# Will this change to a Trainium2 kernel pass its check?

The kernel runs 3 model parts in a row (fastc, vitl, phimoe) on the 8 cores of one Trainium2 chip. It is written with Tile and Bass and kept as a source tree under src/, which a build step joins into one file. The check builds it, runs it in the instruction-level simulator with the race detector on, and compares the outputs with a reference. The source before the change passes.

## The change

~~~diff
--- a/src/common/env.py
+++ b/src/common/env.py
@@ -17,7 +17,7 @@
         self.tc, self.nc, self.ins, self.outs, self.arena = tc, tc.nc, ins, outs, arena
         self.tile, self.bank = arena.tile, arena.bank
         self.semaphores = Semaphores(tc)
-        self.stream = None
+        self.stream, self.center_next = None, 0
         nc = self.nc
         self.zeros, self.spot = arena.tile("zeros"), arena.tile("spot")
         nc.vector.memset(self.spot[:], 0.0)
--- a/src/common/norms.py
+++ b/src/common/norms.py
@@ -3,22 +3,30 @@
     return {"fills" if first else "drains": bank}
 def norm_tasks(sec, env, t, x, ready, banks, eps, write, uses=(), round_x=True, exact=False):
     nc, (_, K, n) = env.nc, x.shape
-    half = n // 2
-    mean, var = sec.bank(banks[0]), sec.bank(banks[1])
-    xb, c, sq, shift, rstd = (t[k] for k in ("xb", "c", "sq", "var", "var" if exact else "rstd"))
-    ident, cost = (env.ident32, 0.5) if exact else (env.ident, 0.15)
+    mean, xb, c = sec.bank(banks[0]), t["xb"], t["c"]
     def product(k):
         return nc.tensor.matmul(mean[:, :n], env.mean[:], (xb if round_x else x)[:, k, :n], start=k == 0, stop=k == K - 1)
-    means, centered, squares, sums = [], [], [], []
+    means, centered = [], []
     for k in range(K):
         copy = ready[k]
         if round_x:
             copy = sec.add("scalar", 0.33, lambda k=k: nc.scalar.activation(xb[:, k, :n], x[:, k], ACT.Copy), [ready[k]], [xb, *uses])
-        means.append(sec.add("tensor", 0.09, lambda k=k: product(k), [copy, *means[-1:]], [xb, env.mean, *uses], **into(mean, k == 0)))
+        tiles = [xb, env.mean, *uses] if round_x else [env.mean, *uses]
+        means.append(sec.add("tensor", 0.09, lambda k=k: product(k), [copy, *means[-1:]], tiles, **into(mean, k == 0)))
     for k in range(K):
         sub = lambda k=k: nc.vector.tensor_tensor(c[:, k, :n], x[:, k], mean[:, :n], ALU.subtract)
         centered.append(sec.add("vector", 0.32, sub, [means[-1], ready[k]], [c, *uses], drains=mean))
-        squares.append(sec.add("scalar", 0.33, lambda k=k: nc.scalar.activation(sq[:, k, :n], c[:, k, :n], ACT.Square), [centered[k]], [c, sq]))
+    return centered_tasks(sec, env, t, c[:, :, :n], centered, banks, eps, write, [c], exact)
+def centered_tasks(sec, env, t, c, ready, banks, eps, write, uses, exact=False):
+    nc, (_, K, n) = env.nc, c.shape
+    half = n // 2
+    wide, var = sec.bank(banks[0]), sec.bank(banks[1])
+    sq, shift, rstd = (t[k] for k in ("sq", "var", "var" if exact else "rstd"))
+    ident, cost = (env.ident32, 0.5) if exact else (env.ident, 0.15)
+    squares, sums = [], []
+    for k in range(K):
+        square = lambda k=k: nc.scalar.activation(sq[:, k, :n], c[:, k, :], ACT.Square)
+        squares.append(sec.add("scalar", 0.33, square, [ready[k]], [*uses, sq]))
     def variance(k):
         for i in range(2):
             part = sq[:, k, i * half : i * half + half]
@@ -31,11 +39,16 @@
     root = sec.add("gpsimd", 0.75, lambda: nc.gpsimd.tensor_tensor(rstd[:half], shift[:half], power, ALU.pow), [shifted], [shift, rstd, env.minus_half])
     def spread():
         for i in range(2):
-            part = mean[:, i * half : i * half + half]
+            part = wide[:, i * half : i * half + half]
             out = nc.tensor.matmul(part, rstd[:half, i : i + 1].to_broadcast([half, P]), ident[:half, :half], start=True, stop=True)
         return out
-    wide = sec.add("tensor", cost, spread, [root], [rstd, ident], fills=mean)
-    return [write(k, c[:, k, :n], mean[:, :n], [wide, centered[k]], [c], mean) for k in range(K)]
+    made = sec.add("tensor", cost, spread, [root], [rstd, ident], fills=wide)
+    return [write(k, c[:, k, :], wide[:, :n], [made, ready[k]], uses, wide) for k in range(K)]
+def plain(sec, env, out, uses):
+    def write(k, c, wide, after, touched, bank):
+        times = lambda: env.nc.vector.tensor_tensor(out[:, k, : c.shape[1]], c, wide, ALU.mult)
+        return sec.add("vector", 0.3, times, after, [*touched, *uses], drains=bank)
+    return write
 def scaled(sec, env, out, n_tile, gain, bias, uses):
     nc = env.nc
     def write(k, c, wide, after, touched, bank):
--- a/src/common/section.py
+++ b/src/common/section.py
@@ -25,8 +25,8 @@
             if t.engine == "tensor":
                 start = t.end - t.cost
                 gap = start - end if end is not None else 0.0
-                if gap > 3 * ZEROS:
-                    for _ in range(min(int((gap - 2 * ZEROS) / ZEROS), 16)):
+                if gap > 0.35:
+                    for _ in range(min(int((gap - 0.2) / ZEROS + 0.5), 16)):
                         out.append(Task("tensor", ZEROS, self._zeros, (), [self.warm, self.env.zeros], 0))
                 end = t.end
             out.append(t)
@@ -44,6 +44,10 @@
         return task
     def run(self):
         order = in_order(self.tasks, self.name)
+        import os
+        if os.environ.get("SHOW") == self.name:
+            for x in order: print("T %7.2f %7.2f %-7s %5d %s" % (x.end - x.cost, x.end, x.engine, x.prio, getattr(x.emit, "__qualname__", "")[:70]))
+        if os.environ.get("SHOW"): print("SECTION", self.name, "%.1f" % max(t.end for t in order), {e: "%.1f" % sum(t.cost for t in order if t.engine == e) for e in ENGINES})
         order = order if self.warm is None else self._fill(order)
         sems, counts, done = self.env.semaphores.next(), dict.fromkeys(ENGINES, 0), {}
         for t in order:
--- /dev/null
+++ b/src/fastc/center.py
@@ -0,0 +1,34 @@
+from src.common.base import ALU, P, X
+from src.fastc import config as c
+BIASES = ("b_o", "b_pw2", "b_f2down")
+def center(sec, env, key, prio, at, sums):
+    nc, w, slot, junk, ends = env.nc, env.stream.take(key), env.stream.slots[key], env.tile("ct_junk"), []
+    means = env.tile("ct_means")
+    first = env.center_next
+    env.center_next += w.shape[1]
+    for k in range(w.shape[1]):
+        mean = means[:, first + k : first + k + 1]
+        to = junk[:, len(sums) % 2, :]
+        add = lambda k=k, mean=mean, to=to: nc.vector.tensor_scalar(to, w[:, k, :], 1.0 / c.D, 0.0, ALU.mult, ALU.add, accum_out=mean)
+        made = sec.add("vector", 0.35, add, sums[-2:-1], [slot, junk, means], prio, at=at)
+        sums.append(made)
+        less = lambda k=k, mean=mean: nc.vector.tensor_scalar_sub(w[:, k, :], w[:, k, :], mean)
+        ends.append(sec.add("vector", 0.25, less, [made], [slot, means], prio + 1))
+    return ends
+def center_biases(sec, env, groups, bank, prio, at):
+    nc, ps, small, sums, out = env.nc, sec.bank(bank), env.tile("ct_b16"), env.tile("ct_sums"), env.tile("ct_bias")
+    tiles = [g.tile for g in groups]
+    copies = [
+        sec.add("vector", 0.1, lambda i=i, g=g: nc.vector.tensor_copy(small[:, i, :], g(BIASES[i])), [], [small, *tiles], prio, at=at) for i, g in enumerate(groups)
+    ]
+    n = len(groups) * c.K
+    product = lambda: nc.tensor.matmul(ps[:, :n], env.mean[:], small[:].rearrange("p i k -> p (i k)"), start=True, stop=True)
+    made = sec.add("tensor", 0.1, product, copies, [small, env.mean], prio, fills=ps)
+    parts = ps[:, :n].rearrange("p (i k) -> p i k", k=c.K)
+    made = sec.add("vector", 0.15, lambda: nc.vector.reduce_sum(sums[:], parts, X), [made], [sums], prio, drains=ps)
+    ends = []
+    for i, g in enumerate(groups):
+        less = lambda i=i, g=g: nc.vector.tensor_scalar_sub(out[:, i, :], g(BIASES[i]), sums[:, i : i + 1])
+        ends.append(sec.add("vector", 0.1, less, [made], [out, sums, *tiles], prio))
+    return ends
+
--- a/src/fastc/conv.py
+++ b/src/fastc/conv.py
@@ -7,10 +7,12 @@
     for i in range(TAPS * c.K):
         put = lambda i=i: nc.gpsimd.tensor_scalar(out[:, i, :], env.ident[:], cols("taps", i), 0.5, ALU.mult, ALU.mult)
         sec.add("gpsimd", 0.35, put, [], [out, env.ident, cols.tile], 800, at=c.WAIT)
-def gated(sec, env, cols, h, ready, mask, banks):
+def halved_bias(sec, env, made):
+    half, bias = env.tile("cv_half"), env.tile("pw1_bias")
+    sec.add("vector", 0.1, lambda: env.nc.vector.tensor_scalar_mul(half[:], bias[:, c.K :], 0.5), [made], [half, bias], 860)
+def gated(sec, env, h, ready, mask, banks):
     nc, w = env.nc, env.stream.take("fastc_pw1")
-    u, halved, gate, value = (env.tile(n) for n in ("cv_u", "cv_half", "cv_gate", "cv_value"))
-    half = sec.add("gpsimd", 0.1, lambda: nc.gpsimd.tensor_scalar_mul(halved[:], cols("b_pw1")[:, c.K :], 0.5), [], [halved, cols.tile])
+    u, bias, halved, gate, value = (env.tile(n) for n in ("cv_u", "pw1_bias", "cv_half", "cv_gate", "cv_value"))
     ring, place, ends = [sec.bank(b) for b in banks], [None, None], []
     for d in range(c.K):
         outs = []
@@ -24,8 +26,8 @@
             if j == 0:
                 act = lambda d=d, ps=ring[i]: nc.scalar.activation(gate[:, d % 2, :], ps[:, : c.WIDE], ACT.Tanh, bias=halved[:, d : d + 1], scale=0.5)
             else:
-                act = lambda d=d, ps=ring[i]: nc.scalar.activation(value[:, d % 2, :], ps[:, : c.WIDE], ACT.Identity, bias=cols("b_pw1", d))
-            outs.append(sec.add("scalar", 0.36, act, [made, half, place[d % 2]], [gate, value, halved, cols.tile], drains=ring[i]))
+                act = lambda d=d, ps=ring[i]: nc.scalar.activation(value[:, d % 2, :], ps[:, : c.WIDE], ACT.Identity, bias=bias[:, d : d + 1])
+            outs.append(sec.add("scalar", 0.36, act, [made, place[d % 2]], [gate, value, halved, bias], drains=ring[i]))
         times = lambda d=d: nc.vector.scalar_tensor_tensor(u[:, d, :], gate[:, d % 2, :], 1.0, value[:, d % 2, :], ALU.add, ALU.mult)
         place[d % 2] = sec.add("vector", 0.3, times, outs, [u, gate, value])
         edge = lambda d=d: nc.vector.tensor_tensor(u[:, d, 132:140], u[:, d, 132:140], mask[:], ALU.mult)
@@ -50,8 +52,8 @@
         silu = lambda: nc.scalar.activation(out[:, k, :n], n_tile[:, k, :n], ACT.Silu, bias=cols("b_dw", k), scale=cols("g_dw", k))
         return sec.add("scalar", 0.36, silu, [first], [n_tile, out, cols.tile])
     return write
-def project_out(sec, env, cols, s, ready, x, out, banks):
-    nc, w, ends = env.nc, env.stream.take("fastc_pw2"), []
+def project_out(sec, env, s, ready, x, out, banks):
+    nc, w, bias, ends = env.nc, env.stream.take("fastc_pw2"), env.tile("ct_bias"), []
     for d in range(c.K):
         ps = sec.bank(banks[d])
         def run(d=d, ps=ps):
@@ -60,8 +62,8 @@
             return last
         made = sec.add("tensor", pe(c.K * c.OWN), run, ready, [s, env.stream.slots["fastc_pw2"]], fills=ps)
         add = lambda d=d, ps=ps: nc.vector.scalar_tensor_tensor(
-            out[:, d, :], ps[:, : c.OWN], cols("b_pw2", d), x[:, d, 4 : 4 + c.OWN], ALU.add, ALU.add
+            out[:, d, :], ps[:, : c.OWN], bias[:, 1, d : d + 1], x[:, d, 4 : 4 + c.OWN], ALU.add, ALU.add
         )
-        ends.append(sec.add("vector", 0.35, add, [made], [out, x, cols.tile], drains=ps))
+        ends.append(sec.add("vector", 0.35, add, [made], [out, x, bias], drains=ps))
     return ends
 
--- a/src/fastc/ffn.py
+++ b/src/fastc/ffn.py
@@ -3,7 +3,7 @@
 from src.common.norms import into
 from src.fastc import config as c
 M = c.FF // P
-def feed_forward(sec, env, cols, which, h, h_ready, base, base_ready, out, banks):
+def feed_forward(sec, env, bias, which, h, h_ready, base, base_ready, out, banks, down_ready=()):
     nc, n, hid, stream = env.nc, out.shape[2], env.tile(f"{which}_hid"), env.stream
     up_banks, down_banks = ([sec.bank(b) for b in ring] for ring in banks)
     active, ends, part = [], [], M // c.UP_LOADS[which]
@@ -15,8 +15,8 @@
                 last = nc.tensor.matmul(ps[:, :n], w[:, k, at : at + P], h[:, k, :n], start=k == 0, stop=k == c.K - 1)
             return last
         made = sec.add("tensor", pe(c.K * n), up, h_ready, [h, stream.slots[key]], fills=up_banks[i])
-        silu = lambda m=m, ps=up_banks[i]: nc.scalar.activation(hid[:, m, :n], ps[:, :n], ACT.Silu, bias=cols(f"b_{which}up", m))
-        active.append(sec.add("scalar", 0.05 + act(n), silu, [made], [hid, cols.tile], drains=up_banks[i]))
+        silu = lambda m=m, ps=up_banks[i]: nc.scalar.activation(hid[:, m, :n], ps[:, :n], ACT.Silu, bias=bias[1][:, m : m + 1])
+        active.append(sec.add("scalar", 0.05 + act(n), silu, [made], [hid, bias[0]], drains=up_banks[i]))
     for d in range(c.K):
         i, made = d % len(down_banks), None
         for g in range(0, M, 4):
@@ -25,7 +25,7 @@
                 for k in range(g, g + 4):
                     last = nc.tensor.matmul(ps[:, :n], w[:, k % 8, d * P : d * P + P], hid[:, k, :n], start=k == 0, stop=k == M - 1)
                 return last
-            made = sec.add("tensor", pe(4 * n), down, [active[g + 3], made], [hid, stream.slots[key]], **into(down_banks[i], g == 0))
+            made = sec.add("tensor", pe(4 * n), down, [active[g + 3], made, *down_ready[g : g + 4]], [hid, stream.slots[key]], **into(down_banks[i], g == 0))
         add = lambda d=d, ps=down_banks[i]: nc.vector.scalar_tensor_tensor(out[:, d, :], ps[:, :n], 0.5, base[:, d, :n], ALU.mult, ALU.add)
         ends.append(sec.add("vector", 0.35, add, [made, base_ready[d]], [out, base], drains=down_banks[i]))
     return ends
--- a/src/fastc/first.py
+++ b/src/fastc/first.py
@@ -5,7 +5,7 @@
 def first_half(env, cols, h, base, raw):
     sec, one, two = env.section("fastc_first", warm=7), cols["f_one"], cols["f_two"]
     x = env.tile("x1")
-    ends = ffn.feed_forward(sec, env, one, "f1", h, [], base, [None] * fc.K, x, ((0, 1, 2), (3, 4)))
+    ends = ffn.feed_forward(sec, env, (one.tile, one("b_f1up")), "f1", h, [], base, [None] * fc.K, x, ((0, 1, 2), (3, 4)))
     out, n, rot = env.tile("qkv_h"), env.tile("ln_n"), env.tile("rot")
     turned = [two.turn_tasks(sec, 6, 4.0), *inputs.table_tasks(sec, env, raw, 6, 10.0), *fh.arrange_weights(sec, env, 12.0)]
     write = scaled(sec, env, out, n, two("g_a"), two("b_a"), [two.tile])
--- /dev/null
+++ b/src/fastc/fold.py
@@ -0,0 +1,28 @@
+from src.common.base import ALU, P
+from src.common.norms import into
+from src.fastc import config as c
+PLAN_OF = {"pw1": ("c", 8), "f2up": ("f2", 16)}
+def fold(sec, env, gains, biases, name, keys, bank, prio, at):
+    nc, ps, norm, blocks = env.nc, sec.bank(bank), PLAN_OF[name][0], PLAN_OF[name][1]
+    small, out, w = env.tile(f"{name}_b16"), env.tile(f"{name}_bias"), [env.stream.take(k) for k in keys]
+    slots, each = [env.stream.slots[k] for k in keys], blocks // len(keys)
+    rounded = sec.add("vector", 0.1, lambda: nc.vector.tensor_copy(small[:], gains(f"b_{norm}")), [], [small, gains.tile], prio)
+    products, done = [], []
+    for i, slot in enumerate(slots):
+        for first in range(0, each, 4):
+            def columns(i=i, first=first):
+                for m in range(first, first + 4):
+                    for k in range(c.K):
+                        to = ps[:, i * each + m : i * each + m + 1]
+                        last = nc.tensor.matmul(to, w[i][:, k, m * P : m * P + P], small[:, k : k + 1], start=k == 0, stop=k == c.K - 1)
+                return last
+            made = sec.add("tensor", 0.45, columns, [rounded, *products[-1:]], [slot, small], prio, at=at, **into(ps, not products))
+            products.append(made)
+        tasks = []
+        for k in range(c.K):
+            scale = lambda i=i, k=k: nc.vector.tensor_scalar_mul(w[i][:, k, :], w[i][:, k, :], gains(f"g_{norm}", k))
+            tasks.append(sec.add("vector", 0.35, scale, [made], [slot, gains.tile], prio + 0.2))
+        done.append(tasks)
+    add = lambda: nc.vector.tensor_tensor(out[:], ps[:, :blocks], biases(f"b_{name}"), ALU.add)
+    return done, sec.add("vector", 0.12, add, products[-1:], [out, biases.tile], prio + 0.1, drains=ps)
+
--- a/src/fastc/mix.py
+++ b/src/fastc/mix.py
@@ -1,10 +1,10 @@
 from src.common.base import ALU, P
 from src.common.costs import pe
 from src.fastc import config as c
-def project_out(sec, env, cols, got, x, out, banks):
+def project_out(sec, env, got, x, out, banks):
     nc, w = env.nc, env.stream.take("fastc_o")
     up = lambda: nc.vector.tensor_copy(got[c.HEAD :, 0::2, :], got[: c.HEAD, 1::2, :])
-    moved, ends = sec.add("vector", 0.6, up, [], [got], at=4.5), []
+    moved, ends, bias = sec.add("vector", 0.4, up, [], [got], at=4.5), [], env.tile("ct_bias")
     for d in range(c.K):
         ps = sec.bank(banks[d])
         def run(d=d, ps=ps):
@@ -12,7 +12,7 @@
                 last = nc.tensor.matmul(ps[:, : c.WIDE], w[:, j, d * P : d * P + P], got[:, 2 * j, :], start=j == 0, stop=j == c.K - 1)
             return last
         made = sec.add("tensor", pe(c.K * c.WIDE), run, [moved], [got, env.stream.slots["fastc_o"]], fills=ps)
-        add = lambda d=d, ps=ps: nc.vector.scalar_tensor_tensor(out[:, d, :], ps[:, : c.WIDE], cols("b_o", d), x[:, d, :], ALU.add, ALU.add)
-        ends.append(sec.add("vector", 0.35, add, [made], [out, x, cols.tile], drains=ps))
+        add = lambda d=d, ps=ps: nc.vector.scalar_tensor_tensor(out[:, d, :], ps[:, : c.WIDE], bias[:, 0, d : d + 1], x[:, d, :], ALU.add, ALU.add)
+        ends.append(sec.add("vector", 0.35, add, [made], [out, x, bias], drains=ps))
     return ends
 
--- a/src/fastc/plan.py
+++ b/src/fastc/plan.py
@@ -22,7 +22,7 @@
     "f1_h": (_COLS, BF16, "start", "f1"),
     "f1_base": (_COLS, F32, "start", "f1"),
     "f1_hid": ((c.FF // 128, c.WIDE), BF16, "f1", "f1"),
-    "x1": (_COLS, F32, "f1", "tail"),
+    "x1": (_COLS, F32, "f1", "f1"),
     "qkv_h": (_COLS, BF16, "f1", "f1"),
     "swap": ((128,), BF16, "start", "f1"),
     "norm_ones": ((c.HEADS, 2 * c.HEADS), BF16, "start", "f1"),
@@ -44,9 +44,19 @@
     "mix_send": ((c.HEADS, c.WIDE), BF16, "att", "e2"),
     "mix_all": ((c.HEADS, c.WIDE), BF16, "e1", "tail"),
     "taps": ((36, 128), BF16, "f1", "tail"),
+    "ct_junk": ((2, c.D), BF16, "att", "tail"),
+    "ct_means": ((24,), F32, "att", "tail"),
+    "ct_b16": ((3, c.K), BF16, "att", "att"),
+    "ct_sums": ((3,), F32, "att", "att"),
+    "ct_bias": ((3, c.K), F32, "att", "tail"),
+    "pw1_b16": ((c.K,), BF16, "att", "tail"),
+    "pw1_bias": ((8,), F32, "att", "tail"),
+    "f2up_b16": ((c.K,), BF16, "tail", "tail"),
+    "f2up_bias": ((16,), F32, "tail", "tail"),
+    "cv_c": (_COLS, F32, "tail", "tail"),
     "x2": (_COLS, F32, "tail", "tail"),
     "cv_h": (_COLS, BF16, "tail", "tail"),
-    "cv_half": ((c.K,), F32, "tail", "tail"),
+    "cv_half": ((c.K,), F32, "att", "tail"),
     "cv_gate": ((2, c.WIDE), F32, "tail", "tail"),
     "cv_value": ((2, c.WIDE), F32, "tail", "tail"),
     "cv_u": (_COLS, BF16, "tail", "tail"),
--- a/src/fastc/tail.py
+++ b/src/fastc/tail.py
@@ -1,43 +1,51 @@
 from concourse import mybir
 from src.common.base import ACT
-from src.common.norms import norm_tasks, norm_tiles, scaled
+from src.common.norms import centered_tasks, norm_tasks, norm_tiles, plain, scaled
 from src.fastc import config as fc
 from src.fastc import conv, ffn, finish, mix
+from src.fastc.center import center
+from src.fastc.fold import fold
 from src.phimoe import keys as pk
 from src.vitl import config as vc
 from src.vitl import fold as vf
-from src.vitl import heads as vh
 def tail(env, cols, got, edge, taps):
-    sec, two, three = env.section("fastc_tail", warm=7), cols["f_two"], cols["f_three"]
-    sec.idle(20, 7)
+    sec, three = env.section("fastc_tail", warm=7), cols["f_three"]
+    sec.idle(18, 7)
     sec.preload(ACT.Silu)
-    vh.prepare(sec, env, 900)
     pk.prepare(sec, env, cols["p_cols"])
-    t, n, x1, x2, x3, x4 = (norm_tiles(env), *(env.tile(k) for k in ("ln_n", "x1", "x2", "x3", "x4")))
-    ends = mix.project_out(sec, env, two, got, x1, x2, (0, 1, 2, 3))
+    t, n, c1, x2, x3, x4 = (norm_tiles(env), *(env.tile(k) for k in ("ln_n", "ln_c", "x2", "x3", "x4")))
+    folded, bias = fold(sec, env, three, three, "f2up", [f"fastc_f2up{i}" for i in range(fc.UP_LOADS["f2"])], 7, 2000, 5.0)
+    sums = []
+    down_ready = [task for i in range(2) for task in center(sec, env, f"fastc_f2down{i}", 3000, 6.0, sums)]
+    ends = mix.project_out(sec, env, got, c1, x2, (0, 1, 2, 3))
     h = env.tile("cv_h")
-    ready = norm_tasks(sec, env, t, x2, ends, (5, 6), fc.EPS, scaled(sec, env, h, n, two("g_c"), two("b_c"), [two.tile]), [x2])
-    vf.fold_biases(sec, env, cols["v_cols"], 6, 20.0)
-    vf.fold_weights(sec, env, cols["v_cols"], 900, 38.0)
-    ready = conv.gated(sec, env, three, h, ready, edge, (0, 1, 2, 3))
+    ready = centered_tasks(sec, env, t, x2[:], ends, (5, 6), fc.EPS, plain(sec, env, h, [h]), [x2])
+    ready = conv.gated(sec, env, h, ready, edge, (0, 1, 2, 3))
     y, ends = conv.convolve(sec, env, taps, ready, (0, 1))
     s = env.tile("cv_s")
-    ready = norm_tasks(sec, env, t, y, ends, (5, 6), fc.EPS, conv.activated(sec, env, three, s, n), [y])
-    ends = conv.project_out(sec, env, three, s, ready, x2, x3, (0, 1, 2, 3))
-    half, base = env.tile("f2_half"), env.tile("f2_base")
-    halved = sec.add("gpsimd", 0.1, lambda: env.nc.gpsimd.tensor_scalar_mul(half[:], three("b_f2down"), 0.5), [], [half, three.tile])
+    ready = norm_tasks(sec, env, {**t, "c": env.tile("cv_c")}, y, ends, (5, 6), fc.EPS, conv.activated(sec, env, three, s, n), [y])
+    ends = conv.project_out(sec, env, s, ready, x2, x3, (0, 1, 2, 3))
+    half, base, centered = env.tile("f2_half"), env.tile("f2_base"), env.tile("ct_bias")
+    halved = sec.add("gpsimd", 0.1, lambda: env.nc.gpsimd.tensor_scalar_mul(half[:], centered[:, 2, :], 0.5), [], [half, centered], -7)
     add = lambda k: env.nc.gpsimd.tensor_scalar_add(base[:, k, :], x3[:, k, :], half[:, k : k + 1])
-    bases = [sec.add("gpsimd", 0.7, lambda k=k: add(k), [ends[k], halved], [base, x3, half]) for k in range(fc.K)]
+    bases = [sec.add("gpsimd", 0.7, lambda k=k: add(k), [ends[k], halved], [base, x3, half], len(sec.tasks) + 60) for k in range(fc.K)]
     h = env.tile("f2_h")
-    ready = norm_tasks(sec, env, t, x3, ends, (5, 6), fc.EPS, scaled(sec, env, h, n, three("g_f2"), three("b_f2"), [three.tile]), [x3])
-    ends = ffn.feed_forward(sec, env, three, "f2", h, ready, base, bases, x4, ((0, 1, 2), (3, 4)))
+    ready = centered_tasks(sec, env, t, x3[:], ends, (5, 6), fc.EPS, plain(sec, env, h, [h]), [x3])
+    up_ready = [*ready, bias, *(task for load in folded for task in load)]
+    up_bias = env.tile("f2up_bias")
+    ends = ffn.feed_forward(sec, env, (up_bias, up_bias), "f2", h, up_ready, base, bases, x4, ((0, 1, 2), (3, 4)), down_ready)
     y0 = env.tile("y0")
-    ready = norm_tasks(sec, env, t, x4, ends, (5, 6), fc.EPS, scaled(sec, env, y0, n, three("g_out"), three("b_out"), [three.tile]), [x4], exact=True)
+    ready = centered_tasks(sec, env, t, x4[:], ends, (5, 6), fc.EPS, scaled(sec, env, y0, n, three("g_out"), three("b_out"), [three.tile]), [x4], exact=True)
     mine = env.tile("n_mine")[:].rearrange("p (k t) -> p k t", k=vc.KY)
     def write(k, c, wide, after, touched, bank):
         times = lambda: env.nc.vector.tensor_tensor(mine[:, k, :], c, wide, mybir.AluOpType.mult)
         return sec.add("vector", 0.3, times, after, [*touched, env.tile("n_mine")], drains=bank)
-    norm_tasks(sec, env, t, y0[:, :, fc.B], ready, (5, 6), vc.EPS, write, [y0], round_x=False)
-    finish.rows(sec, env, y0, ready, (0, 1))
+    norm_tasks(sec, env, {**t, "c": env.tile("cv_c")}, y0[:, :, fc.B], ready, (5, 6), vc.EPS, write, [y0], round_x=False)
+    sec.run()
+def tail_end(env, cols):
+    sec = env.section("fastc_end", warm=7)
+    finish.rows(sec, env, env.tile("y0"), [], (0, 1))
+    vf.fold_weights(sec, env, cols, 900, 0.0)
+    vf.fold_biases(sec, env, cols, 6, 0.0)
     sec.run()
 
--- a/src/phimoe/keys.py
+++ b/src/phimoe/keys.py
@@ -16,7 +16,7 @@
         sec.add("vector" if i % 2 else "scalar", 0.9, take, [made], [out], prio, drains=ps)
 def prepare(sec, env, cols):
     nc, sin, one = env.nc, env.tile("ph_sin"), env.tile("ph_ones")
-    add = lambda run, tile: sec.add("gpsimd", 0.1, run, [], [tile, cols.tile], 950, at=34.0)
+    add = lambda run, tile: sec.add("gpsimd", 0.1, run, [], [tile, cols.tile], 950, at=20.0)
     add(lambda: nc.gpsimd.tensor_copy(sin[:64], cols("sin")[:64]), sin)
     add(lambda: nc.gpsimd.tensor_scalar_mul(sin[64:], cols("sin")[64:], -1.0), sin)
     add(lambda: nc.gpsimd.memset(one[:], 1.0), one)
--- a/src/schedule.py
+++ b/src/schedule.py
@@ -8,8 +8,10 @@
 from src.fastc import config as fc
 from src.fastc import conv, finish, gather, inputs, start
 from src.fastc import heads as fh
+from src.fastc.center import center, center_biases
 from src.fastc.first import first_half
-from src.fastc.tail import tail
+from src.fastc.fold import fold
+from src.fastc.tail import tail, tail_end
 from src.phimoe import attention as pa
 from src.phimoe import config as pc
 from src.phimoe import heads as ph
@@ -18,6 +20,7 @@
 from src.phimoe import tokens as pt
 from src.program import vectors
 from src.vitl import attention as va
+from src.vitl import heads as vh
 from src.vitl import output as vo
 from src.vitl.rest import second_layer_rest
 STAGES = ("start", "f1", "e1", "att", "e2", "tail", "e3", "vatt", "e4", "vout", "ptok", "patt", "pout")
@@ -63,7 +66,13 @@
             for i, name in enumerate(("f_three", "v_cols", "p_cols")):
                 cols[name].turn(i)
             def background(sec):
-                conv.tap_weights(sec, env, cols["f_three"], taps)
+                two, three, sums = cols["f_two"], cols["f_three"], []
+                center_biases(sec, env, (two, three, three), 7, 800, 8.0)
+                center(sec, env, "fastc_o", 810, 11.0, sums)
+                conv.tap_weights(sec, env, three, taps)
+                _, bias = fold(sec, env, two, three, "pw1", ["fastc_pw1"], 7, 850, 14.5)
+                conv.halved_bias(sec, env, bias)
+                center(sec, env, "fastc_pw2", 870, 16.5, sums)
             fa.attend(env, q, k, values, cols["f_two"], background)
             bound.redo(env, "f_at", lambda: fa.attend(env, q, k, values, cols["f_two"]))
             x.send()()
@@ -72,8 +81,10 @@
         n_all, n_mine = env.tile("n_all"), env.tile("n_mine")
         with exchange(env, ("repeat", [(n_all[:], n_mine[:], "R p f -> S p R f")])) as x:
             tail(env, cols, mix_all, env.tile("edge"), taps)
+            landed = x.send()
+            tail_end(env, cols["v_cols"])
             stream.ahead("vitl_up7")
-            x.send()()
+            landed()
         marker = mark(env, n_all)
         stream.ahead("phimoe_q1", marker)
         base = env.tile("v_base")
@@ -84,7 +95,10 @@
         y0 = nc.dram_tensor("y0_all", [fc.T, fc.D], send.dtype)
         with exchange(env, ("repeat", finish.moves(env, y0)), ("rearrange", [(got[:], send[:].rearrange("p (s t) -> p s t", s=8), "R p S f -> S p R f")])) as x:
             stored = x.send(0)
-            va.attend(env, n_all, lambda sec: pk.keys(sec, env, (4, 5), -20))
+            def ahead(sec):
+                pk.keys(sec, env, (4, 5), -20)
+                return vh.prepare(sec, env, -20)
+            va.attend(env, n_all, ahead)
             bound.redo(env, "v_at", lambda: va.attend(env, n_all))
             landed = x.send(1)
             stored()
--- a/src/vitl/attention.py
+++ b/src/vitl/attention.py
@@ -10,7 +10,7 @@
     bounded = ahead is not None
     nc, sec = env.nc, env.section("vitl_attention" if bounded else "vitl_attention_again")
     if bounded:
-        ahead(sec)
+        zeros, ones = ahead(sec)
         sec.idle(22, 7)
         sec.preload(ACT.Exp)
     rows, send, bias = env.tile("v_rows"), env.tile("vmix_send"), env.tile("b_folded")
@@ -29,13 +29,13 @@
         pieces = [[(_span(k, 4 * i, 4), 512 * i) for i in range(2)]]
         at.append(Head(q, k, env.tile(f"vv{h}"), c.ONES[h], lambda x, i: _span(x, i, 1), _span, pieces, [] if bounded else made, h))
         if bounded:
-            at[h].late = lambda end, r, h=h: [parts["q", (end - 1) // 4][0], parts["k", (r - 1) // 4][h]]
+            at[h].late = lambda end, r, h=h: [zeros[h], parts["q", (end - 1) // 4][0], parts["k", (r - 1) // 4][h]]
     steps = [(chunk, h) for chunk in chunks for h in range(2)]
     ready = att.largest(at[0], *chunks[0], 0)
     values = heads.project_values(sec, env, n, (5, 7), 1.4)
     last = values[1][-1]
     for h in range(2):
-        at[h].values = lambda r: [last]
+        at[h].values = lambda r, h=h: [last, ones[h]] if bounded else [last]
     for i, ((first, count), h) in enumerate(steps):
         after = att.largest(at[steps[i + 1][1]], *steps[i + 1][0], i + 1) if i + 1 < len(steps) else None
         def even_out(sums, inv, tasks, bank, i=i, h=h, count=count):
--- a/src/vitl/heads.py
+++ b/src/vitl/heads.py
@@ -8,10 +8,10 @@
         tasks += [fill(q, q[c.HEAD - h * c.HEAD : 2 * c.HEAD - h * c.HEAD, :], 0.0), fill(k, k[c.ONES[h] : c.ONES[h] + 1, :], 1.0)]
     return tasks
 def prepare(sec, env, prio):
-    for h in range(2):
-        k, v = (env.tile(f"v{t}{h}") for t in "kv")
-        for tile, part, value in ((k, k[c.HEAD - h * c.HEAD : 2 * c.HEAD - h * c.HEAD, :], 0.0), (v, v[:, :, c.HEAD :], 1.0)):
-            sec.add("gpsimd", 0.9, lambda part=part, value=value: env.nc.gpsimd.memset(part, value), [], [tile], prio)
+    fill = lambda tile, part, value: sec.add("gpsimd", 0.9, lambda: env.nc.gpsimd.memset(part, value), [], [tile], prio)
+    keys, values = ([env.tile(f"v{t}{h}") for h in range(2)] for t in "kv")
+    zeros = [fill(k, k[c.HEAD - h * c.HEAD : 2 * c.HEAD - h * c.HEAD, :], 0.0) for h, k in enumerate(keys)]
+    return zeros, [fill(v, v[:, :, c.HEAD :], 1.0) for v in values]
 def project(sec, env, n, banks, prio):
     nc = env.nc
     bias, done = env.tile("b_folded"), []
~~~

## Review

The diff moves many tasks between sections and adds in-place weight edits, all through sec.add with tile lists, drains and fills. Starting from the section.py hunk: how does a section order two tasks that touch one tile, and what does run() wait on?

~~~text
$ cat -n src/common/section.py | sed -n '1,80p'
1	from src.common.tasks import ENGINES, Task, in_order
2	ZEROS = 0.22
3	class Section:
4	    def __init__(self, env, name, warm=None):
5	        self.env, self.name, self.tasks, self.banks, self.users = env, name, [], {}, {}
6	        self.warm = None if warm is None else self.bank(warm)
7	    def bank(self, first, width=512):
8	        if first not in self.banks:
9	            self.banks[first] = self.env.bank(first, [width])
10	        return self.banks[first]
11	    def _zeros(self, bank=None):
12	        zeros, out = self.env.zeros, self.warm if bank is None else bank
13	        return self.env.nc.tensor.matmul(out[:, :512], zeros[:, :128], zeros[:], start=True, stop=True)
14	    def idle(self, count, bank, width=512):
15	        for _ in range(count):
16	            self.zeros_task(self.bank(bank, width), -9)
17	    def preload(self, func):
18	        spot = self.env.spot
19	        self.add("scalar", 1.3, lambda: self.env.nc.scalar.activation(spot[:1], spot[:1], func), [], [spot], -9)
20	    def zeros_task(self, bank, prio, at=0.0):
21	        self.add("tensor", ZEROS, lambda: self._zeros(bank), [], [self.env.zeros], prio, fills=bank, at=at)
22	    def _fill(self, order):
23	        out, end = [], None
24	        for t in order:
25	            if t.engine == "tensor":
26	                start = t.end - t.cost
27	                gap = start - end if end is not None else 0.0
28	                if gap > 3 * ZEROS:
29	                    for _ in range(min(int((gap - 2 * ZEROS) / ZEROS), 16)):
30	                        out.append(Task("tensor", ZEROS, self._zeros, (), [self.warm, self.env.zeros], 0))
31	                end = t.end
32	            out.append(t)
33	        return out
34	    def add(self, engine, cost, emit, after=(), uses=(), prio=None, fills=None, drains=None, at=0.0):
35	        drains = [] if drains is None else drains if isinstance(drains, list) else [drains]
36	        banks = [*drains, *([] if fills is None else [fills])]
37	        if fills is not None:
38	            users = self.users.setdefault(id(fills), [])
39	            after, users[:] = [*after, *users], []
40	        task = Task(engine, cost, emit, after, [*uses, *banks], len(self.tasks) if prio is None else prio, at)
41	        for bank in banks:
42	            self.users.setdefault(id(bank), []).append(task)
43	        self.tasks.append(task)
44	        return task
45	    def run(self):
46	        order = in_order(self.tasks, self.name)
47	        order = order if self.warm is None else self._fill(order)
48	        sems, counts, done = self.env.semaphores.next(), dict.fromkeys(ENGINES, 0), {}
49	        for t in order:
50	            counts[t.engine] += 1
51	            t.count = counts[t.engine]
52	            for tile in t.uses:
53	                done.setdefault(id(tile), (tile, {}))[1][t.engine] = t.count
54	        keys = {(sems[e], n): [] for e, n in counts.items() if n}
55	        for tile, last in done.values():
56	            for e, n in last.items():
57	                keys.setdefault((sems[e], n), []).append(tile)
58	        engine = lambda e: getattr(self.env.nc, e)
59	        with self.env.tc.tile_critical(name=self.name, done=keys):
60	            seen = {e: dict.fromkeys(ENGINES, 0) for e in ENGINES}
61	            for t in order:
62	                need = {}
63	                if t.engine == "gpsimd" and t.count > 1:
64	                    need["gpsimd"] = t.count - 1
65	                for d in t.after:
66	                    if d.engine != "tensor" or t.engine != "tensor":
67	                        need[d.engine] = max(need.get(d.engine, 0), d.count)
68	                for e, n in need.items():
69	                    if seen[t.engine][e] < n:
70	                        engine(t.engine).wait_ge(sems[e], n)
71	                        seen[t.engine][e] = n
72	                t.emit().then_inc(sems[t.engine], 1)
~~~

Section.add orders only through after and fills; the zeros of _fill go to the warm bank with no waits and no users entry, while the tail fold accumulates in bank 7, its warm bank. Hazards: zeros over that bank, ln_c lifetime, slots taken twice, moved norm tasks, PSUM bank reuse. Which sections are warm, and who names bank 7?

~~~text
$ grep -rnE 'warm|\.section\(|\.idle\(|ln_c|\.redo\(|norm_tiles|norm_tasks\(' src
src/vitl/rest.py:7:    sec, third, nc = env.section("vitl_up", warm=7), cols["v_cols"], env.nc
src/vitl/rest.py:8:    sec.idle(4, 7)
src/vitl/rest.py:18:    sec = env.section("vitl_down")
src/vitl/attention.py:11:    nc, sec = env.nc, env.section("vitl_attention" if bounded else "vitl_attention_again")
src/vitl/attention.py:14:        sec.idle(22, 7)
src/schedule.py:42:    def warm(count):
src/schedule.py:45:    h, base = start.first_norm(env, cols["f_one"], rows, (1, 2), warm)
src/schedule.py:68:            bound.redo(env, "f_at", lambda: fa.attend(env, q, k, values, cols["f_two"]))
src/schedule.py:88:            bound.redo(env, "v_at", lambda: va.attend(env, n_all))
src/common/section.py:4:    def __init__(self, env, name, warm=None):
src/common/section.py:6:        self.warm = None if warm is None else self.bank(warm)
src/common/section.py:12:        zeros, out = self.env.zeros, self.warm if bank is None else bank
src/common/section.py:30:                        out.append(Task("tensor", ZEROS, self._zeros, (), [self.warm, self.env.zeros], 0))
src/common/section.py:47:        order = order if self.warm is None else self._fill(order)
src/common/env.py:31:    def section(self, name, warm=None):
src/common/env.py:32:        return Section(self, name, warm)
src/common/norms.py:4:def norm_tasks(sec, env, t, x, ready, banks, eps, write, uses=(), round_x=True, exact=False):
src/common/norms.py:66:def norm_tiles(env):
src/fastc/first.py:1:from src.common.norms import norm_tasks, norm_tiles, scaled
src/fastc/first.py:6:    sec, one, two = env.section("fastc_first", warm=7), cols["f_one"], cols["f_two"]
src/fastc/first.py:12:    ready = norm_tasks(sec, env, norm_tiles(env), x, ends, (5, 6), fc.EPS, write, [x])
src/fastc/tail.py:3:from src.common.norms import norm_tasks, norm_tiles, scaled
src/fastc/tail.py:11:    sec, two, three = env.section("fastc_tail", warm=7), cols["f_two"], cols["f_three"]
src/fastc/tail.py:12:    sec.idle(20, 7)
src/fastc/tail.py:16:    t, n, x1, x2, x3, x4 = (norm_tiles(env), *(env.tile(k) for k in ("ln_n", "x1", "x2", "x3", "x4")))
src/fastc/tail.py:19:    ready = norm_tasks(sec, env, t, x2, ends, (5, 6), fc.EPS, scaled(sec, env, h, n, two("g_c"), two("b_c"), [two.tile]), [x2])
src/fastc/tail.py:25:    ready = norm_tasks(sec, env, t, y, ends, (5, 6), fc.EPS, conv.activated(sec, env, three, s, n), [y])
src/fastc/tail.py:32:    ready = norm_tasks(sec, env, t, x3, ends, (5, 6), fc.EPS, scaled(sec, env, h, n, three("g_f2"), three("b_f2"), [three.tile]), [x3])
src/fastc/tail.py:35:    ready = norm_tasks(sec, env, t, x4, ends, (5, 6), fc.EPS, scaled(sec, env, y0, n, three("g_out"), three("b_out"), [three.tile]), [x4], exact=True)
src/fastc/tail.py:40:    norm_tasks(sec, env, t, y0[:, :, fc.B], ready, (5, 6), vc.EPS, write, [y0], round_x=False)
src/fastc/start.py:4:def first_norm(env, cols, rows, banks, warm):
src/fastc/start.py:16:    warm(12)
src/fastc/start.py:21:        warm(count)
src/fastc/plan.py:16:    "ln_c": (_COLS, F32, "f1", "tail"),
src/fastc/attention.py:28:    nc, sec = env.nc, env.section("fastc_attention" if bounded else "fastc_attention_again")
src/fastc/attention.py:33:        sec.idle(24, 7)
~~~

The section lines showed that the order comes from in_order, named in line 1 of src/common/section.py. Where are in_order, the stream take and ahead methods, and the slots defined?

~~~text
$ grep -rnE 'def (in_order|take|ahead|background|attend|rows|fold_weights|fold_biases)|slots|WAIT|UP_LOADS|env\.mean|\.ahead\(' src
src/vitl/mix.py:11:        made = sec.add("tensor", 2.1, run, [], [got, *(env.stream.slots[f"vitl_o{r}"] for r in range(2))], fills=ps)
src/vitl/config.py:6:WAIT = 7.5
src/vitl/mlp.py:45:        made = sec.add("tensor", 2.1, products, ready, [h, stream.slots[key]], fills=ring[b])
src/vitl/mlp.py:62:            made = sec.add("tensor", 1.05, products, [made], [hid[g // 4], stream.slots[key]], **into(ps, g == 0))
src/vitl/rest.py:17:    env.stream.ahead("phimoe_o0")
src/vitl/rest.py:22:    env.stream.ahead("phimoe_o1")
src/vitl/fold.py:3:def fold_weights(sec, env, cols, prio, at):
src/vitl/fold.py:4:    nc, w, slot = env.nc, env.stream.take("vitl_qkv"), env.stream.slots["vitl_qkv"]
src/vitl/fold.py:11:def fold_biases(sec, env, cols, bank, at):
src/vitl/fold.py:12:    nc, w, slot = env.nc, env.stream.take("vitl_qkv"), env.stream.slots["vitl_qkv"]
src/vitl/attention.py:9:def attend(env, n, ahead=None):
src/vitl/heads.py:51:    return sec.add("tensor", 0.9, run, [], [n, folded], prio, fills=ps, at=c.WAIT)
src/schedule.py:27:    env.stream.ahead("fastc_f1up0")
src/schedule.py:29:    env.stream.ahead("fastc_f1down1")
src/schedule.py:32:    env.stream.ahead("fastc_v")
src/schedule.py:60:        stream.ahead("fastc_f2down1", marker)
src/schedule.py:65:            def background(sec):
src/schedule.py:71:        stream.ahead("vitl_up1", marker)
src/schedule.py:75:            stream.ahead("vitl_up7")
src/schedule.py:78:        stream.ahead("phimoe_q1", marker)
src/common/stream.py:6:        self.env, self.loads, self.order, self.tiles, self.slots = env, dict(loads), [k for k, _ in loads], {}, {}
src/common/stream.py:10:    def ahead(self, key, behind=None, queue=None):
src/common/stream.py:30:        self.tiles[key], self.slots[key] = view, slot
src/common/stream.py:31:    def take(self, key):
src/common/stream.py:33:def rows_of(w, first, count, lo=0, hi=None):
src/common/norms.py:11:        return nc.tensor.matmul(mean[:, :n], env.mean[:], (xb if round_x else x)[:, k, :n], start=k == 0, stop=k == K - 1)
src/common/norms.py:17:        means.append(sec.add("tensor", 0.09, lambda k=k: product(k), [copy, *means[-1:]], [xb, env.mean, *uses], **into(mean, k == 0)))
src/common/norms.py:25:            out = nc.tensor.matmul(var[:half, i : i + 1], part, env.mean[:, :1], start=(k, i) == (0, 0), stop=(k, i) == (K - 1, 1))
src/common/norms.py:28:        sums.append(sec.add("tensor", 0.1, lambda k=k: variance(k), [squares[k], *sums[-1:]], [sq, env.mean], **into(var, k == 0)))
src/common/tasks.py:10:def in_order(tasks, name):
src/phimoe/keys.py:13:        made = sec.add("tensor", 0.6, turn, [], [env.stream.slots["phimoe_k_past"], env.ident], prio, fills=ps)
src/fastc/mix.py:14:        made = sec.add("tensor", pe(c.K * c.WIDE), run, [moved], [got, env.stream.slots["fastc_o"]], fills=ps)
src/fastc/config.py:10:WAIT = 6.5
src/fastc/config.py:11:UP_LOADS = {"f1": 4, "f2": 2}
src/fastc/config.py:19:        size = FF // UP_LOADS[f]
src/fastc/config.py:20:        up = [(f"{f}up{i}", ([128, K, size], [(ALL, rows_of(w(f"w_{f}up"), 0, K, size * i, size * i + size))])) for i in range(UP_LOADS[f])]
src/fastc/conv.py:9:        sec.add("gpsimd", 0.35, put, [], [out, env.ident, cols.tile], 800, at=c.WAIT)
src/fastc/conv.py:23:            made = sec.add("tensor", pe(c.K * c.WIDE), run, ready, [h, env.stream.slots["fastc_pw1"]], fills=ring[i])
src/fastc/conv.py:61:        made = sec.add("tensor", pe(c.K * c.OWN), run, ready, [s, env.stream.slots["fastc_pw2"]], fills=ps)
src/fastc/finish.py:3:def rows(sec, env, y, ready, banks):
(50 lines in all)
~~~

The grep showed no warm bank for fastc_attention or vitl_attention, while fastc_tail has warm=7; the loads are issued by ahead calls, f2down1 at src/schedule.py line 60. in_order is in src/common/tasks.py. When does it start a prio 2000 task, and can a tensor gap over 0.35 fall between the bank 7 products and their drain?

~~~text
$ cat -n src/common/tasks.py | sed -n '1,70p'
1	LATENCY = 0.07
2	ENGINES = ("tensor", "scalar", "vector", "gpsimd")
3	class Task:
4	    def __init__(self, engine, cost, emit, after, uses, prio, at=0.0):
5	        self.engine, self.cost, self.emit, self.uses, self.prio, self.at = engine, cost, emit, uses, prio, at
6	        self.after = [t for t in after if t is not None]
7	        self.end = self.count = None
8	def _reach(task, engine):
9	    return task.end + (0.0 if task.engine == engine == "tensor" else LATENCY)
10	def in_order(tasks, name):
11	    left = {e: [t for t in tasks if t.engine == e] for e in ENGINES}
12	    free, out = dict.fromkeys(ENGINES, 0.0), []
13	    while any(left.values()):
14	        best = None
15	        for e, waiting in left.items():
16	            known = [(i, t) for i, t in enumerate(waiting) if all(d.end is not None for d in t.after)]
17	            ready = [(max([free[e], t.at, *(_reach(d, e) for d in t.after)]), t.prio, i) for i, t in known]
18	            if ready:
19	                start = min(r[0] for r in ready)
20	                _, prio, i = min((r for r in ready if r[0] <= max(start, free[e]) + 1e-9), key=lambda r: r[1])
21	                if best is None or (start, prio) < best[:2]:
22	                    best = (start, prio, e, i)
23	        assert best, f"{name}: tasks wait for each other"
24	        start, _, e, i = best
25	        t = left[e].pop(i)
26	        t.end = free[e] = start + t.cost
27	        out.append(t)
28	    return out
~~~

src/schedule.py, a hunk of the diff, holds the section order and the ahead calls other than those of src/vitl/rest.py. In what order do loads, attention, tail and exchanges stand?

~~~text
$ cat -n src/schedule.py | sed -n '24,96p'
24	ORDERED = {mybir.EngineType.PE, mybir.EngineType.Activation, mybir.EngineType.DVE, mybir.EngineType.Pool}
25	def begin(env, cols):
26	    nc, sync = env.nc, env.nc.sync
27	    env.stream.ahead("fastc_f1up0")
28	    rows, pid = inputs.load_tokens(env, sync, nc.scalar)
29	    env.stream.ahead("fastc_f1down1")
30	    raw = inputs.load_tables(env, sync, pid)
31	    cols["f_two"].load(sync)
32	    env.stream.ahead("fastc_v")
33	    cols["f_one"].load(nc.gpsimd)
34	    for name in ("f_three", "v_cols", "p_cols"):
35	        cols[name].load(sync)
36	    for name in ("vitl_b_o", "vitl_b_down"):
37	        spread(env, name, sync)
38	    pa.load_mask(env, sync)
39	    bound.load(env, sync)
40	    pt.load_gain(env, sync)
41	    zeros, bank = env.zeros, env.bank(7, [512])
42	    def warm(count):
43	        for _ in range(count):
44	            nc.tensor.matmul(bank[:], zeros[:, :128], zeros[:], start=True, stop=True)
45	    h, base = start.first_norm(env, cols["f_one"], rows, (1, 2), warm)
46	    fh.constants(env)
47	    gather.load_ones(env, nc.gpsimd)
48	    nc.gpsimd.memset(env.tile("rot")[:], 0.0)
49	    return h, base, raw, gather.prepare(env)
50	def run(env):
51	    nc, stream = env.nc, env.stream
52	    cols = {name: Columns(env, name, specs) for name, specs, _ in vectors(env.ins)}
53	    with env.tc.manual_schedule(engines=ORDERED):
54	        h, base, raw, (q, k, values) = begin(env, cols)
55	        moves = gather.moves(env, q, k, values)
56	        with exchange(env, ("rearrange", moves)) as x:
57	            first_half(env, cols, h, base, raw)
58	            x.send()()
59	        marker = mark(env, q)
60	        stream.ahead("fastc_f2down1", marker)
61	        mix_send, mix_all, taps = env.tile("mix_send"), env.tile("mix_all"), env.tile("taps")
62	        with exchange(env, ("rearrange", [(mix_all[: fc.HEAD], mix_send[: fc.HEAD], "R p S f -> S p R f")])) as x:
63	            for i, name in enumerate(("f_three", "v_cols", "p_cols")):
64	                cols[name].turn(i)
65	            def background(sec):
66	                conv.tap_weights(sec, env, cols["f_three"], taps)
67	            fa.attend(env, q, k, values, cols["f_two"], background)
68	            bound.redo(env, "f_at", lambda: fa.attend(env, q, k, values, cols["f_two"]))
69	            x.send()()
70	        marker = mark(env, mix_all)
71	        stream.ahead("vitl_up1", marker)
72	        n_all, n_mine = env.tile("n_all"), env.tile("n_mine")
73	        with exchange(env, ("repeat", [(n_all[:], n_mine[:], "R p f -> S p R f")])) as x:
74	            tail(env, cols, mix_all, env.tile("edge"), taps)
75	            stream.ahead("vitl_up7")
76	            x.send()()
77	        marker = mark(env, n_all)
78	        stream.ahead("phimoe_q1", marker)
79	        base = env.tile("v_base")
80	        for i in range(2):
81	            part = slice(512 * i, 512 * i + 512)
82	            nc.gpsimd.tensor_tensor(base[:, part], env.tile("y0_b")[:], env.tile("vitl_b_o")[:, part], mybir.AluOpType.add)
83	        got, send = env.tile("vmix_all"), env.tile("vmix_send")
84	        y0 = nc.dram_tensor("y0_all", [fc.T, fc.D], send.dtype)
85	        with exchange(env, ("repeat", finish.moves(env, y0)), ("rearrange", [(got[:], send[:].rearrange("p (s t) -> p s t", s=8), "R p S f -> S p R f")])) as x:
86	            stored = x.send(0)
87	            va.attend(env, n_all, lambda sec: pk.keys(sec, env, (4, 5), -20))
88	            bound.redo(env, "v_at", lambda: va.attend(env, n_all))
89	            landed = x.send(1)
90	            stored()
91	            landed()
92	        marker = mark(env, got)
93	        token_moves = [(env.tile("ph_got")[:], env.tile("ph_send")[:].rearrange("p s k b -> p s (k b)"), "R p S f -> S p R f")]
94	        with exchange(env, ("rearrange", token_moves), ("repeat", vo.moves(env, 0)), ("repeat", vo.moves(env, 1))) as x:
95	            second_layer_rest(env, cols, got)
96	            behind(env, nc.sync.dma_start(env.outs[0][:, :], y0[:, :], max_dma_last_dim=4096), marker, "the store would hold up the mix")
~~~

The grep pointed to src/fastc/attention.py lines 28 and 33 for the section that runs background. Where is idle on bank 7 in this section?

~~~text
$ cat -n src/fastc/attention.py | sed -n '1,75p'
1	from src.common.attention import Attention, Head
2	from src.common.bound import hint, of_norms
3	from src.common.base import ACT, ALU, P
4	from src.fastc import config as c
5	from src.fastc.place import place
6	CHUNKS = [(0, 2), (2, 3), (5, 3), (8, 2)]
7	def _tile(t, i):
8	    start = i * c.OWN if i < 8 else 8 * c.OWN + (i - 8) * P
9	    return t[:, start : start + P]
10	def _span(t, i, n):
11	    if i >= 8:
12	        return t[:, 8 * c.OWN + (i - 8) * P : 8 * c.OWN + (i - 8 + n) * P]
13	    return t[:, : 8 * c.OWN].rearrange("p (r f) -> p r f", r=8)[:, i : i + n, c.B]
14	def _gathered(sec, env, q, k, values, head):
15	    nc, apart = env.nc, env.tile("va_all")
16	    gaps = lambda x: x[: c.HEAD, : 8 * c.OWN].rearrange("p (r f) -> p r f", r=8)[:, :, c.A]
17	    flat = lambda x: x[: c.HEAD, 8 * c.OWN :].rearrange("p (r f) -> p r f", r=8)
18	    close = [sec.add("vector", 0.25, lambda x=x: nc.vector.tensor_copy(flat(x), gaps(x)), [], [x], -3, at=c.WAIT) for x in (q, k)]
19	    moved = []
20	    for i in range(4):
21	        to, src = values[32 * i : 32 * i + 32, 8:, : c.HEAD], apart[:32, i::4, : c.HEAD]
22	        moved.append(sec.add("gpsimd", 0.3, lambda to=to, src=src: nc.gpsimd.tensor_copy(to, src), [], [values, apart], -3, at=c.WAIT))
23	    head.at = c.WAIT
24	    head.late = lambda end, r: close if max(end, r) > 8 else []
25	    head.values = lambda r: moved if r > 8 else []
26	def attend(env, q, k, values, cols, background=None):
27	    bounded = background is not None
28	    nc, sec = env.nc, env.section("fastc_attention" if bounded else "fastc_attention_again")
29	    rows, send = env.tile("mix_rows"), env.tile("mix_send")
30	    pieces = [[(_span(k, 4 * i, 4), 0), (_tile(k, 8 + i), 512)] for i in range(2)]
31	    head, bound = Head(q, k, values, c.HEAD, _tile, _span, pieces), None
32	    if bounded:
33	        sec.idle(24, 7)
34	        sec.preload(ACT.Exp)
35	        _gathered(sec, env, q, k, values, head)
36	        bound = of_norms(sec, env, "f_at", env.tile("va_all"), c.HEAD, c.SCALE, 7, -4, c.WAIT)
37	    att = Attention(sec, env, "f_at", c.T // P, c.SCALE, bound)
38	    chunks = [(0, 4), (4, 4), (8, 2)] if bounded else CHUNKS
39	    ready = att.largest(head, *chunks[0], 0)
40	    for j, (first, n) in enumerate(chunks):
41	        after = att.largest(head, *chunks[j + 1], j + 1) if j + 1 < len(chunks) else None
42	        def scale(sums, inv, after, bank, j=j, n=n):
43	            wide = inv[:, :n].unsqueeze(2).to_broadcast([P, n, c.HEAD])
44	            even = lambda: nc.vector.tensor_tensor(rows[:, j % 2, :n, :], sums[:, :, : c.HEAD], wide, ALU.mult)
45	            return sec.add("vector", 0.08 + n / 15, even, after, [rows, att.t["inv"]], att.clock, drains=bank)
46	        even = att.weighted(head, first, n, ready, scale)
47	        put = lambda ps, last, first=first, n=n: place(sec, env, send, ps, first, n, last, att, cols)
48	        att.turn(lambda i, j=j: rows[:, j % 2, i, :], n, [even], c.HEAD, put)
49	        ready = after
50	    if bounded:
51	        background(sec)
52	        hint(env, "f_at")
53	    sec.run()
54	    return send
~~~

in_order picks the earliest start, then lowest prio, and _fill puts zeros directly before the next tensor task with empty after. Whether the gap behind the last bank 7 product exceeds 0.35 depends on costs. The names pe, WIDE and OWN come from the hunks: what are their values?

~~~text
$ grep -rnE '^(WIDE|OWN|A|B|D|K|FF|P|T|TAPS)\b.*=|def (pe|act)\b|^    return .*(/|\*)|OWN,|WIDE,' src
src/vitl/config.py:3:T, D, FF, HEAD = 1024, 1024, 4096, 64
src/vitl/config.py:4:K, KY = 8, 4
src/vitl/attention.py:8:    return t[:, i * P : (i + n) * P]
src/common/costs.py:1:def pe(columns):
src/common/costs.py:2:    return columns / 1950
src/common/costs.py:3:def act(n):
src/common/costs.py:4:    return 0.15 + n / 1200
src/common/costs.py:6:    return 0.16 + n / 960
src/common/base.py:5:P, CORES = 128, 8
src/common/arena.py:9:    return -(-n // 32) * 32
src/common/stream.py:34:    return w[first * P : (first + count) * P, lo : w.shape[1] if hi is None else hi].rearrange("(k p) n -> p k n", p=P)
src/common/bound.py:8:    return {f"{name}_{k}": (*shape, stage, stage) for k, shape in shapes.items()}
src/common/columns.py:3:    return v.shape[0] // P, [((0, P), v.rearrange("(k p) -> k p", p=P))]
src/common/attention.py:5:WIDE, SCORES, SUMS, LINE = (0, 2), (4, 5), 6, 7
src/common/attention.py:8:    return {f"{name}_{k}": (*shape, stage, stage) for k, shape in shapes.items()}
src/build.py:20:    return SRC.parent / (module.replace(".", "/") + ".py")
src/fastc/config.py:3:T, D, FF, HEADS, HEAD = 1280, 512, 2048, 8, 64
src/fastc/config.py:4:K = D // 128
src/fastc/config.py:5:WIDE, OWN = 176, 168
src/fastc/config.py:7:B, A = slice(0, 128), slice(136, 168)
src/fastc/conv.py:4:TAPS = 9
src/fastc/attention.py:13:    return t[:, : 8 * c.OWN].rearrange("p (r f) -> p r f", r=8)[:, i : i + n, c.B]
~~~

The tensor gap question remains open, and the norms hunk shows the variance, shift, root and spread chain partly. Which costs and engines stand between variance and spread, and what does into give the users list?

~~~text
$ cat -n src/common/norms.py | sed -n '1,70p'
1	from src.common.base import ACT, ALU, P
2	def into(bank, first):
3	    return {"fills" if first else "drains": bank}
4	def norm_tasks(sec, env, t, x, ready, banks, eps, write, uses=(), round_x=True, exact=False):
5	    nc, (_, K, n) = env.nc, x.shape
6	    half = n // 2
7	    mean, var = sec.bank(banks[0]), sec.bank(banks[1])
8	    xb, c, sq, shift, rstd = (t[k] for k in ("xb", "c", "sq", "var", "var" if exact else "rstd"))
9	    ident, cost = (env.ident32, 0.5) if exact else (env.ident, 0.15)
10	    def product(k):
11	        return nc.tensor.matmul(mean[:, :n], env.mean[:], (xb if round_x else x)[:, k, :n], start=k == 0, stop=k == K - 1)
12	    means, centered, squares, sums = [], [], [], []
13	    for k in range(K):
14	        copy = ready[k]
15	        if round_x:
16	            copy = sec.add("scalar", 0.33, lambda k=k: nc.scalar.activation(xb[:, k, :n], x[:, k], ACT.Copy), [ready[k]], [xb, *uses])
17	        means.append(sec.add("tensor", 0.09, lambda k=k: product(k), [copy, *means[-1:]], [xb, env.mean, *uses], **into(mean, k == 0)))
18	    for k in range(K):
19	        sub = lambda k=k: nc.vector.tensor_tensor(c[:, k, :n], x[:, k], mean[:, :n], ALU.subtract)
20	        centered.append(sec.add("vector", 0.32, sub, [means[-1], ready[k]], [c, *uses], drains=mean))
21	        squares.append(sec.add("scalar", 0.33, lambda k=k: nc.scalar.activation(sq[:, k, :n], c[:, k, :n], ACT.Square), [centered[k]], [c, sq]))
22	    def variance(k):
23	        for i in range(2):
24	            part = sq[:, k, i * half : i * half + half]
25	            out = nc.tensor.matmul(var[:half, i : i + 1], part, env.mean[:, :1], start=(k, i) == (0, 0), stop=(k, i) == (K - 1, 1))
26	        return out
27	    for k in range(K):
28	        sums.append(sec.add("tensor", 0.1, lambda k=k: variance(k), [squares[k], *sums[-1:]], [sq, env.mean], **into(var, k == 0)))
29	    shifted = sec.add("vector", 0.15, lambda: nc.vector.tensor_scalar_add(shift[:half], var[:half, :2], eps), [sums[-1]], [shift], drains=var)
30	    power = env.minus_half[:half].to_broadcast([half, 2])
31	    root = sec.add("gpsimd", 0.75, lambda: nc.gpsimd.tensor_tensor(rstd[:half], shift[:half], power, ALU.pow), [shifted], [shift, rstd, env.minus_half])
32	    def spread():
33	        for i in range(2):
34	            part = mean[:, i * half : i * half + half]
35	            out = nc.tensor.matmul(part, rstd[:half, i : i + 1].to_broadcast([half, P]), ident[:half, :half], start=True, stop=True)
36	        return out
37	    wide = sec.add("tensor", cost, spread, [root], [rstd, ident], fills=mean)
38	    return [write(k, c[:, k, :n], mean[:, :n], [wide, centered[k]], [c], mean) for k in range(K)]
39	def scaled(sec, env, out, n_tile, gain, bias, uses):
40	    nc = env.nc
41	    def write(k, c, wide, after, touched, bank):
42	        n = c.shape[1]
43	        first = sec.add("vector", 0.32, lambda: nc.vector.tensor_tensor(n_tile[:, k, :n], c, wide, ALU.mult), after, [*touched, n_tile], drains=bank)
44	        scale, shift = gain[:, k : k + 1], bias[:, k : k + 1]
45	        if k == 3:
46	            last = lambda: nc.scalar.activation(out[:, k, :n], n_tile[:, k, :n], ACT.Identity, bias=shift, scale=scale)
47	            return sec.add("scalar", 0.45, last, [first], [n_tile, out, *uses])
48	        engine, cost = ("gpsimd", 0.42) if k == 1 else ("vector", 0.24)
49	        last = lambda: getattr(nc, engine).tensor_scalar(out[:, k, :n], n_tile[:, k, :n], scale, shift, ALU.mult, ALU.add)
50	        return sec.add(engine, cost, last, [first], [n_tile, out, *uses], len(sec.tasks) + 6)
51	    return write
52	def inverse_root(env, out, var, eps):
53	    env.nc.vector.tensor_scalar_add(out, var, eps)
54	    env.nc.gpsimd.tensor_tensor(out, out, env.minus_half[: out.shape[0]].to_broadcast(list(out.shape)), ALU.pow)
55	def norm_rows(env, t, out, parts, eps):
56	    nc = env.nc
57	    for i, x in enumerate(parts):
58	        nc.vector.bn_stats(t["stats"][:, i, :], x)
59	    nc.vector.bn_aggr(t["aggr"][:], t["stats"][:].rearrange("p a b -> p (a b)"))
60	    inverse_root(env, t["root"][:], t["aggr"][:, 1:2], eps)
61	    for i, x in enumerate(parts):
62	        nc.vector.tensor_scalar(out[:, i, :], x, t["aggr"][:, 0:1], t["root"][:], ALU.subtract, ALU.mult)
63	def gain_bias(env, out, n, gain, bias):
64	    for k in range(n.shape[1]):
65	        env.nc.vector.tensor_scalar(out[:, k], n[:, k], gain[:, k : k + 1], bias[:, k : k + 1], ALU.mult, ALU.add)
66	def norm_tiles(env):
67	    return {n: env.tile(f"ln_{n}") for n in ("xb", "c", "sq", "var", "rstd")}
~~~

The norms lines gave the chain costs; the mix hunk shows the pe helper imported from src.common.costs. How does that file compute a matmul cost?

~~~text
$ grep -rnE . src/common/costs.py
1:def pe(columns):
2:    return columns / 1950
3:def act(n):
4:    return 0.15 + n / 1200
5:def dve(n):
6:    return 0.16 + n / 960
~~~

The grep on stream.py showed that take stands at line 31 and ahead at line 10. When take names a weight twice, as fold, center and the consumers now do, does it load again or free the slot?

~~~text
$ cat -n src/common/stream.py | sed -n '1,40p'
1	from concourse import mybir
2	from src.common.base import P
3	SLOT, SLOTS, LATE = 4096, 13, 5
4	class Stream:
5	    def __init__(self, env, loads, late):
6	        self.env, self.loads, self.order, self.tiles, self.slots = env, dict(loads), [k for k, _ in loads], {}, {}
7	        early = [k for k in self.order if k not in late]
8	        self.place = {k: i % SLOTS for i, k in enumerate(early)} | {k: SLOTS + i for i, k in enumerate(late)}
9	        self.sems = [env.tc.alloc_semaphore(f"slot{i}") for i in range(SLOTS + LATE)]
10	    def ahead(self, key, behind=None, queue=None):
11	        while key not in self.tiles:
12	            name = self.order[len(self.tiles)]
13	            self._load(name, self.place[name], behind, queue or self.env.nc.sync)
14	            behind = None
15	    def _load(self, key, i, behind, queue):
16	        env, (shape, pieces) = self.env, self.loads[key]
17	        size = 1
18	        for n in shape[1:]:
19	            size *= n
20	        assert size <= SLOT, (key, shape)
21	        slot = env.arena.tile("ring", i) if i < SLOTS else env.arena.tile("late_ring", i - SLOTS)
22	        names = "abcd"[: len(shape) - 1]
23	        view = slot[: shape[0], :size].rearrange(f"p ({' '.join(names)}) -> p {' '.join(names)}", **dict(zip(names, shape[1:])))
24	        with env.tc.tile_critical(name="load_" + key, done={(self.sems[i], 16 * len(pieces)): [slot[:]]}) as section:
25	            for index, src in pieces:
26	                queue.dma_start(view[index], src).then_inc(self.sems[i], 16)
27	        if behind is not None:
28	            wait = mybir.DependencyInfo(mybir.DependencyClass.Sync, mybir.DependencyReason.DATA)
29	            env.tc.add_manual_dep(section, behind.ins.name, wait, reason="loads wait for the exchange")
30	        self.tiles[key], self.slots[key] = view, slot
31	    def take(self, key):
32	        return self.tiles[key]
33	def rows_of(w, first, count, lo=0, hi=None):
34	    return w[first * P : (first + count) * P, lo : w.shape[1] if hi is None else hi].rearrange("(k p) n -> p k n", p=P)
35	ALL = (slice(None),)
~~~

stream.py showed that take only returns a stored view: no reload, no freed slot. The cost question is answered: pe is columns/1950, WIDE 176, variance 0.1, shift 0.15, root 0.75. Open, not read: the late ring placement, ln_c placement beside attention tiles, and the accum_out semantics. Does the check report the bank 7 conflict?

## Verdict

1. The change puts fold for f2up into fastc_tail with bank 7, while that section has warm=7; Section.bank returns the same tile for both.
2. Section.add orders idle zeros through users, but _fill creates zeros after ordering, with empty after and no users entry. Previously this section's bias fold used bank 6, outside the filler's reach.
3. Costs: moved ends at 4.9, the first mix product starts at 4.97, and four of 704/1950 = 0.361 end near 6.41. The prio 2000 products of 0.45 then interleave with the variance products: fold 6.51, 7.06, 7.61 and 8.16, the last ending near 8.61; the last variance ends near 8.16.
4. The spread needs 8.16 + 0.07 + 0.15 + 0.07 + 0.75 + 0.07, so it starts at 9.27 or later. The gap is at least 0.66, above 0.35, so at least two zeros matmuls follow the last fold product on the tensor engine.
5. The vector add that drains bank 7 waits for that product; nothing makes the zeros wait for the add. They write all 512 columns while the vector engine reads 16 of them: unordered write and read.
6. In fastc_attention no warm bank is set, so the pw1 fold on bank 7 is spared. stream.take neither reloads nor frees. ln_c placement, late slots and accum_out were not read and stay open; they weigh less than step 5.

Forecast: data race.

## The check

~~~text
tile_stack_fastc_vitl_phimoe.py: 49 modules, 1890 lines
E   concourse.bass_interp.WorkerRaceCondition: Worker process crashed during simulation: 1 (exit code 1), 2 (exit code 1), 3 (exit code 1), 4 (exit code 1), 5 (exit code 1), 6 (exit code 1), 7 (exit code 1), 8 (exit code 1)
E   Worker 1 raised bass_rust.PsumBankConflict: PSUM bank conflict (core 0): DVE READ(bank7_1968) and the earlier PE WRITE(bank7_1968) both use PSUM bank 7, partitions 0-31, and nothing orders them: the earlier instruction is PE instruction #637 and engine DVE is only synchronized with PE instructions through #634. Two engines may not access one 2048-byte PSUM bank within the same 32-partition quadrant at the same time, reads included and whether or not their bytes overlap (here partitions 0-127 on PE and 0-127 on DVE): the bank is one single-ported RAM per partition and the hardware does not arbitrate. On trn2 the NEFF runs to completion and NRT reports TRAINIUM_NC_ERROR_TYPE_PSUM_COLLISION (NRT_EXEC_COMPLETED_WITH_ERR, code 1004), a colliding read can return corrupted data and a colliding Activation or DVE write is mostly dropped; measured for every pairing of a PE write, an Activation read or write and a DVE read or write in one block, clean across quadrants and across banks. Order the two with a semaphore wait, or put them on different banks. (neuron-cc's scheduler fences such pa
E   Prior Instruction I-2151 :  PE Matmult out=[dt.float32@bank7_1968_set:[[512, 128], [1, 512]]] in=[dt.bfloat16@zeros_100_set:[[512, 128], [1, 512]], dt.bfloat16@zeros_100_set:[[512, 128], [1, 128]]] start_tensor_calc=True stop_tensor_calc=True tile_size=(128, 128) tile_position=(0, 0)  update:S[tensor_tasks0]++1 layer=timed_kernel
E   Current Instruction I-2142 : DVE TensorTensor wait:S[tensor_tasks0]>=95 out=[dt.float32@f2up_bias_1975_set:[[16, 128], [1, 16]]] in=[dt.float32@bank7_1968_set:[[512, 128], [1, 16]], dt.float32@f_three_117_set+28:[[92, 128], [1, 16]]] op=AluOpType.add  update:S[vector_tasks0]++1 layer=timed_kernel
E   Prior WRITE AP: PhysicalAccessPattern(ap=[[512, 128], [1, 512]], offset=0, dtype=dt.float32, dynamic_ap_info=None, memref='bank7_1968', memsetref='bank7_1968_set', shape_register=None, bass_ap=None)
E   Current READ AP: PhysicalAccessPattern(ap=[[512, 128], [1, 16]], offset=0, dtype=dt.float32, dynamic_ap_info=None, memref='bank7_1968', memsetref='bank7_1968_set', shape_register=None, bass_ap=None)
E   Prior Instruction Traceback:
E     File "test_sim_stack_fastc_vitl_phimoe.py", line 1161, in test_tile_stack_fastc_vitl_phimoe
E       _rtest()
E     File "test_sim_stack_fastc_vitl_phimoe.py", line 867, in test_tile_stack_fastc_vitl_phimoe
E       _ret = tile_stack_fastc_vitl_phimoe_kernel(tc, ins, outs)
E     File "src/main.py:23, in tile_stack_fastc_vitl_phimoe_kernel
E       schedule__run(env)
E     File "src/schedule.py:83, in schedule__run
E       fastc_tail__tail(env, cols, mix_all, env.tile("edge"), taps)
E     File "src/fastc/tail.py:44, in fastc_tail__tail
E       sec.run()
E     File "src/common/section.py:76, in run
E       t.emit().then_inc(sems[t.engine], 1)
E     File "src/common/section.py:13, in _zeros
E       return self.env.nc.tensor.matmul(out[:, :512], zeros[:, :128], zeros[:], start=True, stop=True)
E   Current Instruction Traceback:
E     File "test_sim_stack_fastc_vitl_phimoe.py", line 1161, in test_tile_stack_fastc_vitl_phimoe
E       _rtest()
E     File "test_sim_stack_fastc_vitl_phimoe.py", line 867, in test_tile_stack_fastc_vitl_phimoe
E       _ret = tile_stack_fastc_vitl_phimoe_kernel(tc, ins, outs)
E     File "src/main.py:23, in tile_stack_fastc_vitl_phimoe_kernel
E       schedule__run(env)
E     File "src/schedule.py:83, in schedule__run
E       fastc_tail__tail(env, cols, mix_all, env.tile("edge"), taps)
E     File "src/fastc/tail.py:44, in fastc_tail__tail
E       sec.run()
E     File "src/common/section.py:76, in run
E       t.emit().then_inc(sems[t.engine], 1)
E     File "src/fastc/fold.py:26, in <lambda>
E       add = lambda: nc.vector.tensor_tensor(out[:], ps[:, :blocks], biases(f"b_{name}"), common_base__ALU.add)
E   (The other workers' errors are in this exception's `raised`, and on stderr.)
1 failed
~~~

## Finding the cause

The run reported the bank 7 conflict at src/common/section.py line 13 against src/fastc/fold.py line 26. The tail hunk hands banks 0 to 3, 5 and 6 to the mix, conv and norms, and 3 and 4 to the down products, whose fills wait for earlier users. Does moving this fold to bank 4 cure the conflict?

The message names a PE write of bank 7 by Section._zeros and the vector add of fold that reads bank 7 into f2up_bias, with only a wait for PE count 95. The tail opens its section with warm=7 and passes 7 to fold, so both hold one PSUM bank. Section._fill inserts zeros after in_order has placed the tasks; they have an empty after and no users entry. They follow the last fold product directly on the tensor engine, because the gap to the spread exceeds 0.35. The add waits for that product alone, so zeros and the read are unordered. The fold call in src/fastc/tail.py with bank 7 set it off. Bank 4 is next filled by the down products of feed_forward, and Section.add makes that fill wait for the earlier users, the add included.

~~~diff
--- a/src/fastc/tail.py
+++ b/src/fastc/tail.py
@@ -14,7 +14,7 @@
     sec.preload(ACT.Silu)
     pk.prepare(sec, env, cols["p_cols"])
     t, n, c1, x2, x3, x4 = (norm_tiles(env), *(env.tile(k) for k in ("ln_n", "ln_c", "x2", "x3", "x4")))
-    folded, bias = fold(sec, env, three, three, "f2up", [f"fastc_f2up{i}" for i in range(fc.UP_LOADS["f2"])], 7, 2000, 5.0)
+    folded, bias = fold(sec, env, three, three, "f2up", [f"fastc_f2up{i}" for i in range(fc.UP_LOADS["f2"])], 4, 2000, 5.0)
     sums = []
     down_ready = [task for i in range(2) for task in center(sec, env, f"fastc_f2down{i}", 3000, 6.0, sums)]
     ends = mix.project_out(sec, env, got, c1, x2, (0, 1, 2, 3))
~~~

The bank 7 conflict should be gone, since the zeros keep bank 7 to themselves and bank 4 is ordered through users. The check will likely pass; the parts not read, ln_c placement and the late ring, are the remaining risk.

~~~text
tile_stack_fastc_vitl_phimoe.py: 49 modules, 1890 lines
Relative error of output 0 in the simulator: 4.649e-03
Relative error of output 1 in the simulator: 5.400e-03
Relative error of output 2 in the simulator: 6.205e-03
1 passed
~~~

## Why

In src/fastc/tail.py the section fastc_tail is opened with warm=7, and the change also gave bank 7 to fold for f2up; Section.bank returns one tile for both. Section._fill in src/common/section.py inserts zeros matmuls into that bank after in_order has run, with an empty after and no entry in users, so nothing makes them wait for the vector add of src/fastc/fold.py that reads the bank into f2up_bias. The first run reported a PsumBankConflict between such a PE write and that add. With only the fold's bank changed from 7 to 4, the check passed. No run isolates the lower gap threshold that the change also gave _fill. In fastc_tail, a fold on the filler's own bank 7 failed, while a fold on another bank held: the earlier bias fold on 6, and the f2up fold on 4.

Read before the verdict: src/common/section.py:1-80, src/common/tasks.py:1-70, src/schedule.py:24-96, src/fastc/attention.py:1-75, src/common/norms.py:1-70, src/common/stream.py:1-40.
